# Will this change to a Trainium2 kernel pass its check?

The kernel runs 3 model parts in a row (falcon, hunyuan, whisper) on the 8 cores of one Trainium2 chip. It is written with Tile and Bass and kept as a source tree under src/, which a build step joins into one file. The check builds it, runs it in the instruction-level simulator with the race detector on, and compares the outputs with a reference. The source before the change passes.

## The change

~~~diff
--- a/src/common/layout.py
+++ b/src/common/layout.py
@@ -48,25 +48,27 @@
     xot=(4, 5), mxt=(3, 7), acc=(0, 1, 2, 4, 5, 6),
     cacc=(0, 1), cs=(3, 4, 7, 3, 0, 1, 4, 7), css=(2,), ctp=(5,), cpv=(6,), m2t=(2,), coacc=(0, 1, 7),
     mean=(3,), var=(4,), gps=(6,), bps=(5,), xps=(6, 7),
-    up=(0, 1, 2, 3, 4, 5), dn=(6, 7, 6, 0, 1, 2) + (0, 1) * 6,
+    up=(0, 1, 2, 3, 4, 5), dn=(6, 7, 6, 0, 1, 2) + (0, 1) * 4 + (0, 1, 3, 0),
 )
 WHISPER = dict(
     mem0=R1 + 16896, mem1=R1 + 19456, mem2=R1 + 22016,
-    memT=R1, w_up=R0, w_down=R2, w_coO=R0 + 22528, w_coC=R0 + 25088,
+    memT=R1, w_down=R2, w_coO=R0 + 22528, w_coC=R0 + 25088,
+    P0=E1 + 17280, P1=E2,
 )
 WHISPER_EARLY = [(E1, R2), (E2, E3), (R4 + 9280, R4 + 17856)]
+WHISPER_UP = [(E1 + 7680, E1 + 17280), (E2 + 17280, E2 + 19840), (E2 + 3200, E2 + 5760)]
 WHISPER_BESIDE = [(R3, E2), (R1 + 7680, R1 + 16896), (R5, R5 + 11072), (R4 + 17856, R0), (R0 + 31744, R5),
                   (R0 + 16896, R0 + 22528), (R2 + 16896, R2 + 19712)]
-WHISPER_BEHIND = [(R1 + 16896, R1 + 25344), (R0 + 26368, R0 + 31744), (R0 + 12800, R0 + 16896), (R4, R4 + 9280),
-                  (R2 + 12800, R2 + 16896), (R2 + 19712, R1)]
-WHISPER_KEPT = WHISPER_BESIDE + WHISPER_BEHIND
+WHISPER_BEHIND = [(R1 + 16896, R1 + 25344)]
+WHISPER_TAIL = [(R1, R1 + 7680)]
+WHISPER_KEPT = WHISPER_BESIDE + WHISPER_BEHIND + WHISPER_TAIL
 WHISPER_BANKS = dict(
     lnA=(5,), hT=(7, 5), b_qkv=(2,), xres=(3,), qk=(6,), v=(7,),
     qkT=(5,), qkcT=(7,), s=(6, 5, 7), sPT=(6,), smix=(5,),
     ahead=(2, 0, 1), memT=(0, 1), kv=(2, 3, 4), kv_late=(6, 7),
     x=(5, 6), gram=(7,),
     cqrows=(0,), cqgb=(5,), cq=(7,), cqT=(7,), cqcT=(5,),
-    cs=(0, 3), PT=(0, 3, 1, 4), norm=(0,), co=(2,), coc=(5,),
+    cs=(0, 3), PT=(0, 1, 3, 4), norm=(0,), co=(2,), coc=(5,),
     upgb=(4,), x2t=(7,), up=(0, 1, 2, 3, 4), dn=(7, 5, 0), ln3=(6,), red=(4,),
 )
 def _apart(what, spans):
@@ -76,7 +78,7 @@
 def _of(places, **sizes):
     return [(places[key], places[key] + size) for key, size in sizes.items()]
 def check():
-    for kept in (FALCON_KEPT, HUNYUAN_KEPT + EARLY, WHISPER_KEPT + WHISPER_EARLY):
+    for kept in (FALCON_KEPT, HUNYUAN_KEPT + EARLY, WHISPER_KEPT + WHISPER_EARLY, WHISPER_UP):
         _apart("spans of a layer", kept + [SHARED])
     down = _of(FALCON, w_up0=32 * KB, outbuf=32 * KB, h2=12 * KB, own=3 * KB, x2=8 * KB, w_down1=32 * KB,
                recv=24 * KB, rest=8 * KB)
@@ -98,7 +100,9 @@
     down.append((R2 + 19712, R2 + 33792))
     down += _of(WHISPER, memT=7680)
     _apart("whisper's first stages beside hunyuan's down projection", down + HUNYUAN_KEPT + WHISPER_EARLY + WHISPER_BESIDE)
-    late = _of(WHISPER, memT=7680, w_up=12800, w_down=12800, w_coO=2560, w_coC=1280)
-    outg = (HUNYUAN["outg0"], HUNYUAN["outg0"] + 2816)
-    _apart("whisper's x beside its own tiles", late + WHISPER_KEPT + WHISPER_EARLY + [outg])
+    late = _of(WHISPER, memT=7680, w_down=12800, w_coO=2560, w_coC=1280)
+    late += _of(HUNYUAN, w_down=16896, t4=7744, recv0=5632)
+    late += [(HUNYUAN["hid"] + 4608, HUNYUAN["hid"] + 9216), (R2 + 14080, R2 + 16896)]
+    late += [(HUNYUAN["outg"] + 2816, HUNYUAN["outg"] + 16896)]
+    _apart("whisper's x beside its own tiles", late + WHISPER_BESIDE + WHISPER_BEHIND + WHISPER_EARLY)
 
--- a/src/hunyuan/ffn.py
+++ b/src/hunyuan/ffn.py
@@ -5,7 +5,7 @@
 from src.common.topology import arms
 from src.hunyuan.config import D, HALF, HT, KT, NT, SL
 def alloc_ffn(k):
-    k.hid = k.at("hid", [128, HT, NT, 128], BF)
+    k.hid = [k.at("hid", [128, 3, HT, 128], BF, plus=4608 * hf) for hf in range(2)]
     k.u3 = k.ring("u3", [128, 8, HALF], F32, 3)
     k.t4 = k.ring("t4", [128, 4, SL], F32, 2)
     k.o = k.ring("o", [128, SL], BF, NT)
@@ -28,7 +28,7 @@
     nc = k.nc
     u = k.u3.next()
     nc.vector.tensor_tensor(u[:], up[:], k.rall[:, :, HALF * hf:HALF * hf + HALF], ALU.mult)
-    dst = k.hid[:, ht, 3 * hf:3 * hf + 3, :].rearrange("p i (r j) -> p r i j", r=8)
+    dst = k.hid[hf][:, :, ht, :].rearrange("p i (r j) -> p r i j", r=8)
     gelu(nc, dst, u[:].rearrange("p r (i j) -> p r i j", j=16), k.bup[:, ht:ht + 1])
 @scoped
 def up_first(k, meanwhile):
@@ -52,11 +52,11 @@
     def chunk(self, tt, c):
         k, nc = self.k, self.k.nc
         if c == 0:
-            key, plus = (("part", 0), ("part", 2816), ("part", 5632), ("recv", 0), ("recv0", 0), ("part", 0))[tt]
+            key, plus = (("part", 0), ("part", 2816), ("part", 5632), ("recv", 0), ("recv0", 0), ("recv0", 0))[tt]
             self.parts[tt] = k.at(key, [128, D], BF, "part", plus=plus)
         part, cols = self.parts[tt], slice(512 * c, min(512 * c + 512, D))
         d = k.bank("dn", [128, 512], F32)[:, 0:cols.stop - cols.start]
-        self.ran(k.wdn.moving(nc, d, lambda ht: k.hid[:, ht, tt, :], cols))
+        self.ran(k.wdn.moving(nc, d, lambda ht: k.hid[tt // 3][:, tt % 3, ht, :], cols))
         def out():
             copy(nc, ACT, part[:, cols], d)
             if cols.stop == D:
--- a/src/whisper/background.py
+++ b/src/whisper/background.py
@@ -88,11 +88,8 @@
     k.exchange.pair(moves, "local")
 @scoped
 def swap_v(k, lo, hi):
-    tiles = range(lo, hi)
     def moves(par):
-        own, other = (0, 192) if par == 0 else (192, 0)
-        to_sibling = [(k.vr[:, f, 0:128], k.vn[:, f, other : other + 128]) for f in tiles]
-        to_sibling += [(k.vr[:, f, 128:192], k.vn[:, f, 128:192]) for f in tiles]
-        return [(1, to_sibling), (0, [(k.vo[:, f, :], k.vn[:, f, own : own + 128]) for f in tiles])]
+        at = slice(128, 320) if par == 0 else slice(0, 192)
+        return [(1, [(k.vr[:, f, :], k.vn[:, f, at]) for f in range(lo, hi)])]
     k.exchange.pair(moves, "local")
 
--- a/src/whisper/context.py
+++ b/src/whisper/context.py
@@ -1,13 +1,14 @@
 from src.common.arena import Memory
 from src.common.base import ENG
 from src.common.context import Context
-from src.common.layout import WHISPER, WHISPER_BANKS, WHISPER_EARLY, WHISPER_KEPT
+from src.common.layout import WHISPER, WHISPER_BANKS, WHISPER_EARLY, WHISPER_KEPT, WHISPER_UP
 from src.common.ordering import scoped
 from src.common.topology import by_arms
 from src.whisper.config import CW, HF, TC
 class Whisper(Context):
     def __init__(self, program):
-        memory = Memory(program.arena, WHISPER, WHISPER_KEPT, WHISPER_BANKS, early=WHISPER_EARLY)
+        frames = dict(early=WHISPER_EARLY, up=WHISPER_UP)
+        memory = Memory(program.arena, WHISPER, WHISPER_KEPT, WHISPER_BANKS, **frames)
         super().__init__(program, "whisper", 2, memory)
         self.mark = {}
         self.first = []
@@ -21,7 +22,8 @@
 def core_registers(k):
     values = dict(
         o_at=lambda r: 32 * (r % 2), c_at=lambda r: 128 - 128 * (r % 2), col0=lambda r: CW * r,
-        k_at=lambda r: HF * (r % 2), t_at=lambda r: TC * (r % 2),
+        k_at=lambda r: HF * (r % 2), v_at=lambda r: 192 * (r % 2), t_at=lambda r: TC * (r % 2),
+        ro_at=lambda r: 64 * (r % 2), rc_at=lambda r: 128 - 128 * (r % 2),
     )
     for name, value in by_arms(k.tc, k.nc, k.nc.tensor, ENG.PE, values).items():
         setattr(k, name, value)
--- a/src/whisper/cross_attn.py
+++ b/src/whisper/cross_attn.py
@@ -93,7 +93,7 @@
 @scoped
 def cross_exp(k, j):
     nc, flat, jj = k.nc, k.scores[j], slice(j, j + 1)
-    k.P.append(k.keep(f"P{j}", [120, 2 * HF], BF))
+    k.P.append(k.at(f"P{j}", [120, 2 * HF], BF))
     for n in range(1 + j):
         w = 2 * HF // (1 + j)
         part = slice(w * n, w * n + w)
@@ -138,24 +138,25 @@
     nc = k.nc
     first = not hasattr(k, "oT")
     if first:
-        k.oT = k.bank("co", [128, T], F32)
+        k.oT = k.bank("co", [128, 2 * T], F32)
         k.oC = k.bank("coc", [64, TC], F32)
     for n, (g, f) in enumerate(tiles):
         kt = 6 * g + f
         fl = dict(start=first and n == 0, stop=last and n == len(tiles) - 1)
         if g == 0:
-            v = [k.vo[:, f, 0:64], k.vo[:, f, 64:128], k.vn[:, f, 128:192]]
+            o, c = k.vn[:, f, bass.ds(k.v_at, 128)], k.vn[:, f, 128:192]
         else:
-            v = [k.vr[:, f, 64 * h : 64 * h + 64] for h in range(3)]
-        nc.tensor.matmul(k.oT[0:64, :], lhsT=v[0], rhs=k.PT[:, kt, 0:T], **fl)
-        nc.tensor.matmul(k.oT[64:128, :], lhsT=v[1], rhs=k.PT[:, kt, T : 2 * T], **fl)
-        nc.tensor.matmul(k.oC[:, :], lhsT=v[2], rhs=k.PT[:, kt, 2 * T : 240], **fl)
+            o, c = k.vr[:, f, bass.ds(k.ro_at, 128)], k.vr[:, f, bass.ds(k.rc_at, 64)]
+        nc.tensor.matmul(k.oT[:], lhsT=o, rhs=k.PT[:, kt, 0 : 2 * T], **fl)
+        nc.tensor.matmul(k.oC[:], lhsT=c, rhs=k.PT[:, kt, 2 * T : 240], **fl)
 @scoped
 def cross_out(k):
     nc = k.nc
     k.cmixO = k.keep("cmixO", [128, T], BF)
     k.cmixC = k.keep("cmixC", [64, TC], BF)
-    nc.vector.tensor_tensor(out=k.cmixO[:], in0=k.oT[:], in1=k.norm[:, 0:T], op=ALU.mult)
+    for h in range(2):
+        p = slice(64 * h, 64 * h + 64)
+        nc.vector.tensor_tensor(out=k.cmixO[p, :], in0=k.oT[p, T * h : T * h + T], in1=k.norm[p, 0:T], op=ALU.mult)
     nc.vector.tensor_tensor(out=k.cmixC[:], in0=k.oC[:], in1=k.norm[0:64, T : T + TC], op=ALU.mult)
 @scoped
 def gather_cmix(k):
--- a/src/whisper/loads.py
+++ b/src/whisper/loads.py
@@ -1,4 +1,5 @@
 from src.common.base import BF, NC
+from src.common.ordering import hold
 from src.common.stream import Load
 from src.common.vectors import rows_load, side_by_side
 from src.common.weights import Weight, rows_along
@@ -40,15 +41,20 @@
         loads.append(rows_load(k, tile, inputs))
     k.b_qkv = k.ahead("b_qkv", [1, 3 * CW], BF)
     return loads + [side_by_side(k, k.b_qkv, ("b_q", "b_k", "b_v"), CW)]
+def landed(k):
+    for ap in k.first:
+        hold(k.nc.sync, ap)
+    k.first = []
 def late_weights(k):
+    landed(k)
     k.w_coO = k.at("w_coO", [128, NC, CW], BF)
     k.w_coC = k.at("w_coC", [64, 4, CW], BF)
     wco = k.ins["w_co"][:, :].rearrange("(i r) c -> r i c", r=320)
-    k.w_up = weight(k, "w_up", UP, 2, whole=True)
+    k.w_up = weight(k, "w_up", UP, 2, frame="up")
     co = [Load(k.w_coO, [(k.w_coO[:, 0::2], wco[0:128])]), Load(k.w_coO, [(k.w_coO[:, 1::2], wco[192:320])])]
     co += [Load(k.w_coC, [(k.w_coC[:], wco[128:192])])]
-    return co + k.w_up.loads()
-def late_down(k):
+    return k.w_up.loads()[0:3] + co
+def last_weights(k):
     k.w_down = weight(k, "w_down", D, 1, NM, whole=True)
-    return k.w_down.loads()
+    return k.w_up.loads()[3:] + k.w_down.loads()
 
--- a/src/whisper/mlp.py
+++ b/src/whisper/mlp.py
@@ -110,7 +110,7 @@
     k.yc = k.keep("yc", [T, CW], BF)
     nc.vector.tensor_tensor(out=k.yc[:], in0=ps[:], in1=k.res3[:], op=ALU.add)
 def settle_exit(k):
-    for ap in k.first:
+    for ap in k.received:
         hold(k.nc.sync, ap)
 @scoped
 def gather_output(k):
--- a/src/whisper/plan.py
+++ b/src/whisper/plan.py
@@ -8,7 +8,7 @@
     co_projection, cross_mix, cross_norm, cross_out, cross_q, cross_q_tiles, cross_qc_tile, cross_scores,
     cross_exp, cross_max, cross_spread, cross_transpose, fold_cq, gather_cmix, spread_cq, swap_cq,
 )
-from src.whisper.loads import late_down, late_weights, load_rest
+from src.whisper.loads import last_weights, late_weights, load_rest
 from src.whisper.mlp import exchange_partials, final_residual, fold_up, gather_output, mlp, reduce_columns
 from src.whisper.project import o_projection, residual, residual_columns
 from src.whisper.self_attn import (
@@ -28,7 +28,6 @@
     k.kco = k.keep("kco", [128, HF], BF)
     k.kcr = k.keep("kcr", [128, HF], BF)
     k.vr = k.keep("vr", [128, NF, 192], BF)
-    k.vo = k.keep("vo", [128, NF, 128], BF)
     k.CO = k.keep("CO", [128, NC, T], BF)
     k.CM = k.keep("CM", [64, NC, TC], BF)
     k.X2 = k.keep("X2", [128, NK, T], BF)
@@ -37,9 +36,9 @@
     k.Y3 = k.keep("Y3", [128, NK * T], BF)
     k.OUT = Rows(k.keep("OUT", [T, NC, CW], BF))
     shared = [
-        k.qkc_in, k.cqc, k.MO, k.MC, k.X1, k.kx, k.kcr, k.vr, k.vo, k.CO, k.CM, k.X2, k.ST1, k.ST2, k.Y3, k.OUT,
+        k.qkc_in, k.cqc, k.MO, k.MC, k.X1, k.kx, k.kcr, k.vr, k.CO, k.CM, k.X2, k.ST1, k.ST2, k.Y3, k.OUT,
     ]
-    k.first += [t[:] for t in shared if t is not k.OUT]
+    k.received = [t[:] for t in shared if t is not k.OUT]
     return shared
 def start(k):
     k.nc.scalar.preload_act_table_set("natural_log_exp_and_others")
@@ -67,6 +66,7 @@
     evacuate_qk(k)
     swap_c(k)
     project_qkv(k, 2)
+    k.bg.loads += late_weights(k)
     self_transposes(k)
     run("D30")
     self_scores(k, 0)
@@ -85,46 +85,44 @@
     self_transposes_c(k)
     run("D42")
     self_scores(k, 2)
-    run("k_bias own")
+    run("k_bias own K00 K01")
     self_softmax(k, 2)
-    run("D50")
     self_mix_transpose(k, (2,))
     self_mix(k, (2,))
     gather_mixC(k)
     k.res1 = residual(k, k.xb, 4, 0, "res1")
-    run("D51 D52 K00 K01")
+    run("K10 K11 K20 K21")
     down.finish(2)
-    run("K10")
-    o_projection(k, lambda: run("K11 K20"), lambda: run("M0 K21"))
+    run("M0 norms")
+    o_projection(k, lambda: run("T30 T31"), lambda: run("T40 K30"))
 def to_cross_mix(k, down):
-    bg, run, warm = k.bg, k.bg.run, lambda n, bank: keep_warm(k, n, bank)
-    bg.loads += late_weights(k)
-    run("norms T30 T31")
+    bg, run = k.bg, k.bg.run
+    bg.loads += last_weights(k)
+    run("K31 T41")
     fold_cq(k)
     down.finish(3)
-    run("T40 K30 K31")
+    run("M2 K40 K41")
     spread_cq(k)
-    run("M2 T41 T50")
     swap_k(k, 0, 4)
-    run("T51")
+    run("T50 T51 v_bias")
     cross_q(k)
     down.settle()
-    run("K40 K41 K50 K51 M4 v_bias", load=False)
+    run("K50 K51 M4")
     swap_cq(k)
     cross_q_tiles(k)
     bg.settle()
     swap_k(k, 4, 6)
     k.kv = "kv_late"
     k.res2 = residual(k, k.x1f, 5, 2, "res2", more=6)
-    steps = [*down.steps(4), *down.steps(5)]
+    steps = down.steps(4)
     def value(f, load=True, swap=1):
         run(" ".join(unit for unit in ("V%d0" % f, "V%d1" % f) if unit in bg.units), load=load)
         bg.settle()
         if swap:
             swap_v(k, f + 1 - swap, f + 1)
-        steps.pop(0)()
+        if steps:
+            steps.pop(0)()
     value(0, swap=0)
-    bg.loads += late_down(k)
     value(1, swap=2)
     value(2)
     run("V30")
@@ -138,32 +136,35 @@
     cross_exp(k, 1)
     k.nc.scalar.preload_act_table_set("gelu_apprx_tanh_and_others")
     value(4, load=False)
+    cross_transpose(k, 0, 0)
+    cross_transpose(k, 0, 1)
     cross_norm(k, 0)
     value(5, load=False)
-    cross_transpose(k, 0, 0)
     cross_transpose(k, 1, 0)
-    cross_transpose(k, 0, 1)
     cross_transpose(k, 1, 1)
-    warm(1, 6)
-    cross_mix(k, [(g, f) for g in range(2) for f in range(4)] + [(0, 4), (1, 4)])
     cross_norm(k, 1)
+    cross_mix(k, [(0, f) for f in range(6)] + [(1, f) for f in range(5)])
+    fold_up(k, (0,))
     cross_spread(k)
-    warm(4, 6)
-    cross_mix(k, [(0, 5), (1, 5)], last=True)
+    cross_mix(k, [(1, 5)], last=True)
     cross_out(k)
     gather_cmix(k)
 def to_output(k, down):
-    keep_warm(k, 2, 6)
-    fold_up(k, (0, 1, 2))
-    keep_warm(k, 9, 6)
-    co_projection(k, lambda: keep_warm(k, 3, 3))
+    run = lambda names: k.bg.run(names, load=False)
+    run("D50 D51")
+    fold_up(k, (1,))
+    co_projection(k, lambda: fold_up(k, (2,)))
+    run("D52")
+    k.bg.settle()
     fold_up(k, (3, 4))
     hold(k.nc.sync, k.X2[:])
-    down.store(*range(6))
+    down.store(*range(5))
     final_residual(k)
-    keep_warm(k, 7, 6)
+    keep_warm(k, 3, 6)
     mlp(k)
     exchange_partials(k)
+    down.finish(5)
+    down.store(5)
     k.exchange.settle("local")
     keep_warm(k, 9, 5)
     reduce_columns(k)
~~~

## Review

The diff moves whisper tiles in src/common/layout.py and drops spans from WHISPER_KEPT, so the first thing to know is where each base lies and which tiles share it. What are the values of R0 to R5 and E1 to E3, and which HUNYUAN and WHISPER names lie there?

~~~text
$ cat -n src/common/layout.py | sed -n '1,75p'
1	KB = 1024
2	END = 207 * KB + 512
3	SHARED = (209920, END)
4	FALCON = dict(
5	    w_up0=0, w_up1=16 * KB,
6	    x_late=0,
7	    h_in=16 * KB,
8	    w_o=32 * KB,
9	    mix_in=48 * KB,
10	    outbuf=32 * KB,
11	    own=76 * KB,
12	    h2=64 * KB,
13	    x2=80 * KB,
14	    mix_src=88 * KB,
15	    x=92 * KB, xn=100 * KB, h=108 * KB, w_qkv=124 * KB, v=148 * KB, ka=153 * KB, qa=161 * KB, pt=169 * KB,
16	    mix=181 * KB, junk=182 * KB,
17	    w_up2=92 * KB, w_up3=108 * KB, w_down1=124 * KB, w_down2=140 * KB, recv=156 * KB, part=168 * KB,
18	    rest=181 * KB,
19	)
20	FALCON_KEPT = [(189 * KB, SHARED[0])]
21	FALCON_BANKS = dict(acc=(0, 1), s0=(2,), s1=(3,), st=(4,), pv=(6, 7))
22	R4 = 0
23	R0 = R4 + 24640
24	R5 = R0 + 32768
25	E1 = R5 + 13824
26	R2 = E1 + 21440
27	R1 = R2 + 34144
28	R3 = R1 + 30976
29	E2 = R3 + 16896
30	E3 = E2 + 23904
31	HUNYUAN = dict(
32	    wmodA=156 * KB, wmodB=167 * KB, cond=180 * KB, silt=180 * KB + 352, sil=180 * KB + 384, part66=180 * KB + 416,
33	    mods=R2, bm01r=R2 + 11264, wqkv=R2 + 16896, bqkvr=R2 + 28512, hrows=R2 + 29920,
34	    bqkv=R2 - 1056, sq=R2 - 1568, ss=R2 - 1184, hT=R2, zn=R2 + 30048, z=R3 + 5632,
35	    w_o=R1, w_cq=R0, w_co=R2, qT=R4, kT=R4 + 3072, V=R4 + 6144, pt=R4 + 8288, mix=R4 + 22112,
36	    memx=R3, wckv=R5 + 8192,
37	    p=R4, cpt=R4 + 4096, mix2=R4 + 7168, mix2T=R4 + 9984, q2=R4 + 12096, x2b=R4 + 13632, csq=R4 + 15744,
38	    qc=R5, cT=R5 + 3072, x2rows=R5 + 5184, rall=R5 + 8000, x2tok=R5 + 11072, cAll=R3,
39	    w_up=R1, part=R1 + 16896, w_down=R0, hid=R0 + 22528,
40	    t4=R4, o=R4 + 5632, xb=R4 + 7168, u3=R4 + 17856, recv0=R1 + 25344, outg0=R1 + 28160, recv=R2, outg=R2 + 16896,
41	)
42	EARLY = [(E1, R2 - 1568), (E2, E3)]
43	HUNYUAN_KEPT = [(E3, SHARED[0])]
44	HUNYUAN_BANKS = dict(
45	    condT=(5,), modps=(6, 7), b01ps=(5,), bqkvps=(6,), turnh=(4,),
46	    tp=(4, 5, 6, 7),
47	    e=(0, 2),
48	    xot=(4, 5), mxt=(3, 7), acc=(0, 1, 2, 4, 5, 6),
49	    cacc=(0, 1), cs=(3, 4, 7, 3, 0, 1, 4, 7), css=(2,), ctp=(5,), cpv=(6,), m2t=(2,), coacc=(0, 1, 7),
50	    mean=(3,), var=(4,), gps=(6,), bps=(5,), xps=(6, 7),
51	    up=(0, 1, 2, 3, 4, 5), dn=(6, 7, 6, 0, 1, 2) + (0, 1) * 6,
52	)
53	WHISPER = dict(
54	    mem0=R1 + 16896, mem1=R1 + 19456, mem2=R1 + 22016,
55	    memT=R1, w_up=R0, w_down=R2, w_coO=R0 + 22528, w_coC=R0 + 25088,
56	)
57	WHISPER_EARLY = [(E1, R2), (E2, E3), (R4 + 9280, R4 + 17856)]
58	WHISPER_BESIDE = [(R3, E2), (R1 + 7680, R1 + 16896), (R5, R5 + 11072), (R4 + 17856, R0), (R0 + 31744, R5),
59	                  (R0 + 16896, R0 + 22528), (R2 + 16896, R2 + 19712)]
60	WHISPER_BEHIND = [(R1 + 16896, R1 + 25344), (R0 + 26368, R0 + 31744), (R0 + 12800, R0 + 16896), (R4, R4 + 9280),
61	                  (R2 + 12800, R2 + 16896), (R2 + 19712, R1)]
62	WHISPER_KEPT = WHISPER_BESIDE + WHISPER_BEHIND
63	WHISPER_BANKS = dict(
64	    lnA=(5,), hT=(7, 5), b_qkv=(2,), xres=(3,), qk=(6,), v=(7,),
65	    qkT=(5,), qkcT=(7,), s=(6, 5, 7), sPT=(6,), smix=(5,),
66	    ahead=(2, 0, 1), memT=(0, 1), kv=(2, 3, 4), kv_late=(6, 7),
67	    x=(5, 6), gram=(7,),
68	    cqrows=(0,), cqgb=(5,), cq=(7,), cqT=(7,), cqcT=(5,),
69	    cs=(0, 3), PT=(0, 3, 1, 4), norm=(0,), co=(2,), coc=(5,),
70	    upgb=(4,), x2t=(7,), up=(0, 1, 2, 3, 4), dn=(7, 5, 0), ln3=(6,), red=(4,),
71	)
72	def _apart(what, spans):
73	    spans = sorted(spans)
74	    for (_, end), (start, _) in zip(spans, spans[1:]):
75	        assert end <= start, (what, end, start)
~~~

The layout lines gave the bases: R0 is 24640, E1 71232, R2 92672, R1 126816, R3 157792, E2 174688, E3 198592. P0 now starts at E1 + 17280 and P1 at E2, both inside spans of WHISPER_EARLY, and those spans exclude no ahead or early tiles. The diff passes frames early and up to Memory from src/common/arena.py. How does Memory place keep, at and frame requests?

~~~text
$ cat -n src/common/arena.py | sed -n '1,80p'
1	from src.common.base import bytes_of
2	from src.common.layout import END
3	BANK = 2048
4	class Arena:
5	    def __init__(self, tc, stack):
6	        self.sbuf = stack.enter_context(tc.sbuf_pool(name="arena", bufs=1))
7	        self.psum = stack.enter_context(tc.psum_pool(name="banks", bufs=1))
8	        self.serial = 0
9	    def _name(self, name):
10	        self.serial += 1
11	        return f"{name}_{self.serial}"
12	    def tile(self, name, shape, dtype, offset):
13	        assert offset + bytes_of(shape, dtype) <= END, (name, shape, offset)
14	        return self.sbuf.tile(list(shape), dtype, name=self._name(name), offset=offset)
15	    def bank(self, name, shape, dtype, bank):
16	        return self.psum.tile(list(shape), dtype, name=self._name(name), offset=BANK * bank)
17	class Frame:
18	    def __init__(self, arena, spans):
19	        self.arena, self.spans = arena, [list(span) for span in spans]
20	    def take(self, size):
21	        for span in self.spans:
22	            if span[0] + size <= span[1]:
23	                span[0] += size
24	                return span[0] - size
25	        raise MemoryError(f"{size} bytes, left: {self.spans}")
26	    def tile(self, name, shape, dtype):
27	        return self.arena.tile(name, shape, dtype, self.take(bytes_of(shape, dtype)))
28	class Ring:
29	    def __init__(self, arena, name, shape, dtype, offset=0, n=1, banks=None):
30	        self.arena, self.name, self.shape, self.dtype = arena, name, shape, dtype
31	        self.offset, self.banks, self.turn = offset, banks, 0
32	        self.n = n if banks is None else len(banks)
33	    def next(self):
34	        k, self.turn = self.turn % self.n, self.turn + 1
35	        if self.banks is not None:
36	            return self.arena.bank(self.name, self.shape, self.dtype, self.banks[k])
37	        return self.arena.tile(self.name, self.shape, self.dtype, self.offset + k * bytes_of(self.shape, self.dtype))
38	class Turns:
39	    def __init__(self, tiles):
40	        self.tiles, self.turn = tiles, 0
41	    def next(self):
42	        self.turn += 1
43	        return self.tiles[(self.turn - 1) % len(self.tiles)]
44	class Memory:
45	    def __init__(self, arena, places, kept, banks, **frames):
46	        self.arena, self.places, self.banks = arena, places, banks
47	        self.kept = Frame(arena, kept)
48	        self.frames = {name: Frame(arena, spans) for name, spans in frames.items()}
49	        self.taken = dict.fromkeys(banks, 0)
50	    def at(self, key, shape, dtype, name=None, plus=0):
51	        return self.arena.tile(name or key, shape, dtype, self.places[key] + plus)
52	    def keep(self, name, shape, dtype, frame=None):
53	        return self.frame(frame).tile(name, shape, dtype)
54	    def frame(self, name):
55	        return self.kept if name is None else self.frames[name]
56	    def ring(self, key, shape, dtype, n=1, frame=None):
57	        if key in self.banks:
58	            return Ring(self.arena, key, shape, dtype, banks=self.banks[key])
59	        if key in self.places:
60	            return Ring(self.arena, key, shape, dtype, self.places[key], n)
61	        return Ring(self.arena, key, shape, dtype, self.frame(frame).take(n * bytes_of(shape, dtype)), n)
62	    def bank(self, key, shape, dtype, at=None, name=None):
63	        if at is None:
64	            banks = self.banks[key]
65	            at = banks[self.taken[key] % len(banks)]
66	            self.taken[key] += 1
67	        return self.arena.bank(name or key, shape, dtype, at)
~~~

The same layout lines do not show when tiles live, while the diff reorders src/whisper/plan.py. In what order do the whisper stages run, and which tiles are kept?

~~~text
$ cat -n src/whisper/plan.py | sed -n '14,93p'
14	from src.whisper.self_attn import (
15	    gather_mixC, gather_mixO, evacuate_qk, evacuate_v, ln1_normalize, ln1_transpose, project_qkv, self_mix,
16	    self_mix_transpose, self_scores, self_softmax, self_transposes, self_transposes_c, swap_c,
17	)
18	from src.whisper.vectors import constants, feature_columns, late_constants, more_constants, qkv_bias, row_tables
19	def take_rows(k, rows):
20	    k.x = rows.view(D, tokens=slice(0, T))
21	def receive_tiles(k):
22	    k.qkc_in = k.keep("qkc_in", [T, 2, 32], BF)
23	    k.cqc = k.keep("cqc", [T, 64], BF)
24	    k.MO = k.keep("MO", [128, NC, T], BF)
25	    k.MC = k.keep("MC", [128, 2, T], BF)
26	    k.X1 = k.keep("X1", [128, NK, T], BF)
27	    k.kx = k.keep("kx", [128, HF], BF)
28	    k.kco = k.keep("kco", [128, HF], BF)
29	    k.kcr = k.keep("kcr", [128, HF], BF)
30	    k.vr = k.keep("vr", [128, NF, 192], BF)
31	    k.vo = k.keep("vo", [128, NF, 128], BF)
32	    k.CO = k.keep("CO", [128, NC, T], BF)
33	    k.CM = k.keep("CM", [64, NC, TC], BF)
34	    k.X2 = k.keep("X2", [128, NK, T], BF)
35	    k.ST1 = k.keep("ST1", [T, NC, 2])
36	    k.ST2 = k.keep("ST2", [T, NC, 2])
37	    k.Y3 = k.keep("Y3", [128, NK * T], BF)
38	    k.OUT = Rows(k.keep("OUT", [T, NC, CW], BF))
39	    shared = [
40	        k.qkc_in, k.cqc, k.MO, k.MC, k.X1, k.kx, k.kcr, k.vr, k.vo, k.CO, k.CM, k.X2, k.ST1, k.ST2, k.Y3, k.OUT,
41	    ]
42	    k.first += [t[:] for t in shared if t is not k.OUT]
43	    return shared
44	def start(k):
45	    k.nc.scalar.preload_act_table_set("natural_log_exp_and_others")
46	    core_registers(k)
47	    constants(k)
48	def to_x1(k, down):
49	    k.bg = background(k)
50	    k.bg.units.update(down.units)
51	    down.ran = lambda last: setattr(k, "last", last)
52	    run, warm = k.bg.run, lambda n, bank=4: keep_warm(k, n, bank)
53	    down.tile(1)
54	    k.lnA, out = feature_columns(k, k.rowsA, "lnA", "lnA", F32)
55	    out()
56	    qkv_bias(k)
57	    hold(k.nc.sync, k.x)
58	    load_rest(k)
59	    more_constants(k)
60	    ln1_normalize(k)
61	    run("D20 D21 D22")
62	    ln1_transpose(k)
63	    out = residual_columns(k)
64	    project_qkv(k, 0)
65	    project_qkv(k, 1)
66	    out()
67	    evacuate_qk(k)
68	    swap_c(k)
69	    project_qkv(k, 2)
70	    self_transposes(k)
71	    run("D30")
72	    self_scores(k, 0)
73	    self_scores(k, 1)
74	    evacuate_v(k)
75	    run("D31 D32")
76	    self_softmax(k, 0)
77	    self_softmax(k, 1)
78	    self_mix_transpose(k, (0, 1))
79	    self_mix(k, (0, 1))
80	    gather_mixO(k)
81	    row_tables(k)
82	    late_constants(k)
83	    down.finish(1)
84	    run("D40 D41")
85	    self_transposes_c(k)
86	    run("D42")
87	    self_scores(k, 2)
88	    run("k_bias own")
89	    self_softmax(k, 2)
90	    run("D50")
91	    self_mix_transpose(k, (2,))
92	    self_mix(k, (2,))
93	    gather_mixC(k)
~~~

Arena.tile (arena.py:12-14) names tiles at raw offsets in one pool with bufs=1, and receive_tiles (plan.py:21-43) lists the tiles that get remote data. The diff moves part 5 from part to recv0, which part 4 also uses, and src/hunyuan/ffn.py decides that. Who fills recv and recv0?

~~~text
$ cat -n src/hunyuan/ffn.py | sed -n '1,80p'
1	from src.common.base import ALU, AXX, BF, ENG, F32, block
2	from src.common.evacuate import ACT, copy, gelu
3	from src.common.ordering import hold, scoped, under
4	from src.common.tensor import accumulate
5	from src.common.topology import arms
6	from src.hunyuan.config import D, HALF, HT, KT, NT, SL
7	def alloc_ffn(k):
8	    k.hid = k.at("hid", [128, HT, NT, 128], BF)
9	    k.u3 = k.ring("u3", [128, 8, HALF], F32, 3)
10	    k.t4 = k.ring("t4", [128, 4, SL], F32, 2)
11	    k.o = k.ring("o", [128, SL], BF, NT)
12	@scoped
13	def prepare_up(k, k0, k1):
14	    nc = k.nc
15	    if k0 == 0:
16	        k.bps = k.bank("bps", [128, HT, 2], F32)
17	        k.bup = k.keep("bup", [128, HT])
18	    for kt in range(k0, k1):
19	        w, s, last = k.wup.row(kt), k.s3[:, kt, :], kt == KT - 1
20	        accumulate(nc, [(k.bps[:, ht, :], w[:, block(ht)], s, ht == 0 and kt == 0, last) for ht in range(HT)])
21	        nc.vector.tensor_scalar(k.wup.row(kt), k.wup.row(kt), k.modT[:, 2 * KT + kt:2 * KT + kt + 1], None, ALU.mult)
22	    if k1 == KT:
23	        nc.vector.tensor_reduce(k.bup[:], k.bps[:], AXX, ALU.add)
24	        nc.vector.tensor_tensor(k.bup[:], k.bup[:], k.vecT[:, k.vcol["b_up"]:k.vcol["b_up"] + HT], ALU.add)
25	def up_matmul(k, up, hf, ht, kts=None):
26	    k.wup.stationary(k.nc, up[:], lambda kt: k.cAll[hf][:, :, kt, :], block(ht), kts)
27	def up_finish(k, up, hf, ht):
28	    nc = k.nc
29	    u = k.u3.next()
30	    nc.vector.tensor_tensor(u[:], up[:], k.rall[:, :, HALF * hf:HALF * hf + HALF], ALU.mult)
31	    dst = k.hid[:, ht, 3 * hf:3 * hf + 3, :].rearrange("p i (r j) -> p r i j", r=8)
32	    gelu(nc, dst, u[:].rearrange("p r (i j) -> p r i j", j=16), k.bup[:, ht:ht + 1])
33	@scoped
34	def up_first(k, meanwhile):
35	    ups = [k.bank("up", [128, 8, HALF], F32) for ht in range(HT)]
36	    for kt in range(KT):
37	        for ht in range(HT):
38	            up_matmul(k, ups[ht], 0, ht, [kt])
39	        if kt in meanwhile:
40	            meanwhile[kt]()
41	    for ht in range(HT):
42	        up_finish(k, ups[ht], 0, ht)
43	@scoped
44	def up_second(k, ht):
45	    up = k.bank("up", [128, 8, HALF], F32)
46	    up_matmul(k, up, 1, ht)
47	    up_finish(k, up, 1, ht)
48	class Down:
49	    def __init__(self, k):
50	        self.k, self.parts, self.ran = k, {}, lambda last: None
51	        self.units = {f"D{tt}{c}": (lambda tt=tt, c=c: self.chunk(tt, c)) for tt in range(NT) for c in range(3)}
52	    def chunk(self, tt, c):
53	        k, nc = self.k, self.k.nc
54	        if c == 0:
55	            key, plus = (("part", 0), ("part", 2816), ("part", 5632), ("recv", 0), ("recv0", 0), ("part", 0))[tt]
56	            self.parts[tt] = k.at(key, [128, D], BF, "part", plus=plus)
57	        part, cols = self.parts[tt], slice(512 * c, min(512 * c + 512, D))
58	        d = k.bank("dn", [128, 512], F32)[:, 0:cols.stop - cols.start]
59	        self.ran(k.wdn.moving(nc, d, lambda ht: k.hid[:, ht, tt, :], cols))
60	        def out():
61	            copy(nc, ACT, part[:, cols], d)
62	            if cols.stop == D:
63	                how = dict(rearrange="R p (S n) -> S p R n", sizes={"n": SL})
64	                k.exchange.broadcast(k.recv[tt][:], part[:], "down" if tt else "sent", **how)
65	        return out
66	    def tile(self, tt):
67	        with self.k.nc.named_scope(f"down_tile{tt}"):
68	            for c in range(3):
69	                self.chunk(tt, c)()
70	    def finish(self, tt):
71	        for step in self.steps(tt):
72	            step()
73	    def steps(self, tt):
74	        k, nc = self.k, self.k.nc
75	        r, cell = k.recv[tt], {}
76	        def half():
77	            cell["t4"] = k.t4.next()
78	            nc.vector.tensor_tensor(cell["t4"][:], r[:, 0:4, :], r[:, 4:8, :], ALU.add)
79	            if tt:
80	                hold(nc.sync, r[:])
~~~

The diff reads vr, kx, first and received across modules, and the plan lines show only one place where first grows. Where in src are first, hold and settle used, and where are outg, outg0 and recv0 placed?

~~~text
$ grep -rnE '\.first\b|def hold|hold\(|shared|outg|recv0|"recv"|def settle|\.settle\(|ready|announce' src
src/hunyuan/plan.py:54:    k.recv = [k.at("recv0", [128, 8, SL], BF)]
src/hunyuan/plan.py:55:    k.outg = [Rows(k.at("outg0", [128, 8, SL], BF))]
src/hunyuan/plan.py:56:    k.exchange.open(Block([*k.cAll, k.rall, k.x2tok, k.recv[0], k.outg[0]], 8))
src/hunyuan/plan.py:119:    k.recv += [k.at("recv", [128, 8, SL], BF, plus=2816 * i) for i in range(1, NT)]
src/hunyuan/plan.py:120:    k.outg += [Rows(k.at("outg", [128, 8, SL], BF, plus=2816 * i)) for i in range(1, NT)]
src/hunyuan/plan.py:121:    return [*k.recv[1:], *k.outg[1:]]
src/hunyuan/attention.py:56:        ready = [out[3 * (n // 2) + i], out[keys.stop // P - 1]]
src/hunyuan/attention.py:57:        a = op(name, {"pe": (mm_us(len(keys)), pe)}, ready, 42 + n, opens=("tp", "m"), scope=name)
src/hunyuan/attention.py:68:    def exponential(n, pair, ready):
src/hunyuan/attention.py:70:        a = op(tag, {"pe": (mm_us(384, 2), lambda: scores_turned(k, unit(n), pair, st.open()))}, ready, 46 + n, opens="e", scope=tag)
src/hunyuan/attention.py:85:        ready = [shift(n, parts)] + ([divided[n - 3]] if n == 3 else [])
src/hunyuan/attention.py:86:        divided[n] = values(n, [exponential(n, pair, ready) for pair in range(3)])
src/hunyuan/ffn.py:55:            key, plus = (("part", 0), ("part", 2816), ("part", 5632), ("recv", 0), ("recv0", 0), ("part", 0))[tt]
src/hunyuan/ffn.py:80:                hold(nc.sync, r[:])
src/hunyuan/ffn.py:90:                k.outg[tt].share(k.exchange, o[:], "sent")
src/hunyuan/ffn.py:92:                k.outg[tt].to_rank0(k.exchange, o[:], own=True, group="down")
src/hunyuan/ffn.py:94:    def settle(self):
src/hunyuan/ffn.py:95:        self.k.exchange.settle("down")
src/hunyuan/ffn.py:102:                        k.outg[tt].store(k.nc.sync, k.out[block(tt), :])
src/hunyuan/ahead.py:31:    a = op("h_silu.tanh", {"act": (0.4, lambda: silu_tanh(k))}, [a, f.hid_ready[0][0]], 8, scope="h_silu")
src/hunyuan/ahead.py:69:    op("h_table", {"act": (1.3, table)}, [f.hid_ready[3][3]], 8, scope="h_table")
src/hunyuan/ahead.py:89:    settled = f.settle("settle_parts", "all", f.copied[3, 3], 9.0, 8.5)
src/hunyuan/ahead.py:93:    shared = send("h_share", lambda: text_share(k), [opened, gained], 4, 8.0)
src/hunyuan/ahead.py:94:    gathered = send("gather3", gather_last, [shared, f.finished], 6, 8.0)
src/hunyuan/ahead.py:97:        hold(k.nc.sync, k.Vall[:])
src/hunyuan/ahead.py:155:    ready = op("alloc", {"dve": (1.4, alloc)}, [f.down_pe[3, 3]], 4, scope="h_alloc")
src/hunyuan/ahead.py:174:        deps, first, a = [*turned[tt // 2], ready], None, None
src/whisper/mlp.py:112:def settle_exit(k):
src/whisper/mlp.py:113:    for ap in k.first:
src/whisper/mlp.py:114:        hold(k.nc.sync, ap)
src/whisper/plan.py:39:    shared = [
src/whisper/plan.py:42:    k.first += [t[:] for t in shared if t is not k.OUT]
src/whisper/plan.py:43:    return shared
src/whisper/plan.py:57:    hold(k.nc.sync, k.x)
src/whisper/plan.py:111:    down.settle()
src/whisper/plan.py:115:    bg.settle()
src/whisper/plan.py:122:        bg.settle()
src/whisper/plan.py:161:    hold(k.nc.sync, k.X2[:])
src/whisper/plan.py:167:    k.exchange.settle("local")
src/whisper/loads.py:24:    k.first += [load.tile[:] for load in [*w_qkv, *k.w_ck.loads(), *w_o, *k.rest[1], *k.w_cv.loads()]]
(121 lines in all)
~~~

The grep and read showed that recv0 holds hunyuan's recv[0] (hunyuan/plan.py:54) and that chunk places part 4 there, and the diff adds part 5. ffn.py:64 sends tile 5 in group down, while down.settle is at whisper/plan.py:111, before the moved D52. What does the rest of Down do after the settle?

~~~text
$ cat -n src/hunyuan/ffn.py | sed -n '72,110p'
72	            step()
73	    def steps(self, tt):
74	        k, nc = self.k, self.k.nc
75	        r, cell = k.recv[tt], {}
76	        def half():
77	            cell["t4"] = k.t4.next()
78	            nc.vector.tensor_tensor(cell["t4"][:], r[:, 0:4, :], r[:, 4:8, :], ALU.add)
79	            if tt:
80	                hold(nc.sync, r[:])
81	        def total():
82	            t4 = cell["t4"]
83	            nc.vector.tensor_tensor(t4[:, 0:2, :], t4[:, 0:2, :], t4[:, 2:4, :], ALU.add)
84	            nc.vector.tensor_tensor(t4[:, 0, :], t4[:, 0, :], t4[:, 1, :], ALU.add)
85	        def rows():
86	            t4, o = cell["t4"], k.o.next()
87	            nc.vector.tensor_tensor(t4[:, 1, :], t4[:, 0, :], k.gsl[:], ALU.mult)
88	            nc.vector.tensor_tensor(o[:], t4[:, 1, :], k.x2tok[:, tt, :], ALU.add)
89	            if tt == 0:
90	                k.outg[tt].share(k.exchange, o[:], "sent")
91	            else:
92	                k.outg[tt].to_rank0(k.exchange, o[:], own=True, group="down")
93	        return [under(nc, f"down_finish{tt}", step) for step in (half, total, rows)]
94	    def settle(self):
95	        self.k.exchange.settle("down")
96	    def store(self, *tts):
97	        k = self.k
98	        with k.nc.named_scope("down_store"):
99	            for _, rank in arms(k.tc, ENG.SP):
100	                if rank == 0:
101	                    for tt in tts:
102	                        k.outg[tt].store(k.nc.sync, k.out[block(tt), :])
~~~

The ffn lines use k.exchange.broadcast and settle with the group names down and sent. Which file defines broadcast, settle, pair, share and to_rank0?

~~~text
$ grep -rnE '^class |def |semaphore|\.sem\b|wait_ge|clear' src/common
src/common/evacuate.py:3:def copy(nc, engine, out, in_):
src/common/evacuate.py:5:def shift(nc, engine, out, in_, bias):
src/common/evacuate.py:9:def scale_shift(nc, engine, out, in_, scale, bias):
src/common/evacuate.py:13:def scale(nc, engine, out, in_, factor):
src/common/evacuate.py:17:def gelu(nc, out, in_, bias):
src/common/evacuate.py:19:def spread(col, n):
src/common/evacuate.py:21:def hi_lo(nc, hi, lo, x):
src/common/evacuate.py:24:class Drain:
src/common/evacuate.py:25:    def __init__(self, tc):
src/common/evacuate.py:27:    def _sem(self, engine):
src/common/evacuate.py:29:            self.sems[engine] = self.tc.alloc_semaphore("drain_" + engine)
src/common/evacuate.py:31:    def run(self, name, reads, parts):
src/common/evacuate.py:41:                (self.nc.scalar if engine == ACT else self.nc.vector).wait_ge(self.sems["pe"], n + 1)
src/common/handover.py:3:class Rows:
src/common/handover.py:4:    def __init__(self, tile):
src/common/handover.py:6:    def __getitem__(self, key):
src/common/handover.py:8:    def share(self, exchange, src, group=None):
src/common/handover.py:10:    def to_rank0(self, exchange, src, lanes=reaching, cut=slice(None), **how):
src/common/handover.py:12:    def view(self, width, first=0, count=NC, tokens=slice(None)):
src/common/handover.py:14:    def store(self, queue, out, first=0, count=NC, cut=slice(None)):
src/common/base.py:12:def block(i, n=1):
src/common/base.py:14:def bytes_of(shape, dtype):
src/common/arena.py:4:class Arena:
src/common/arena.py:5:    def __init__(self, tc, stack):
src/common/arena.py:9:    def _name(self, name):
src/common/arena.py:12:    def tile(self, name, shape, dtype, offset):
src/common/arena.py:15:    def bank(self, name, shape, dtype, bank):
src/common/arena.py:17:class Frame:
src/common/arena.py:18:    def __init__(self, arena, spans):
src/common/arena.py:20:    def take(self, size):
src/common/arena.py:26:    def tile(self, name, shape, dtype):
src/common/arena.py:28:class Ring:
src/common/arena.py:29:    def __init__(self, arena, name, shape, dtype, offset=0, n=1, banks=None):
src/common/arena.py:33:    def next(self):
src/common/arena.py:38:class Turns:
src/common/arena.py:39:    def __init__(self, tiles):
src/common/arena.py:41:    def next(self):
src/common/arena.py:44:class Memory:
src/common/arena.py:45:    def __init__(self, arena, places, kept, banks, **frames):
src/common/arena.py:50:    def at(self, key, shape, dtype, name=None, plus=0):
(189 lines in all)
~~~

Down.store (ffn.py:96-102) reads outg on SP under arms, and every to_rank0 in ffn.py is in group down. The second grep was cut at 40 lines, so it did not show the exchange. Where exactly are the exchange's settle, open, pair and broadcast?

~~~text
$ grep -rnE 'def (settle|open|pair|broadcast|hold|under|next_in|finish|run|join|close|_send|send|gather)\b|settle_exit|group|plan_' src/common
src/common/evacuate.py:31:    def run(self, name, reads, parts):
src/common/handover.py:8:    def share(self, exchange, src, group=None):
src/common/handover.py:9:        exchange.broadcast(self.tile[:], src, group, repeat="R p f -> S p R f")
src/common/stream.py:20:        total = [16 * sum(len(load.parts) for load in group) for group in plan]
src/common/stream.py:21:        done = {(sem, n): [load.tile for load in group] for sem, n, group in zip(sems, total, plan)}
src/common/stream.py:24:            for sem, group in zip(sems, plan):
src/common/stream.py:25:                for load in group:
src/common/tensor.py:7:        mm = nc.tensor.matmul(out, lhsT=lhsT, rhs=rhs, start=opens, stop=last, skip_group_check=True)
src/common/exchange.py:32:    def open(self, block):
src/common/exchange.py:35:        opened = self.tc.collective(replica_groups=CHIP, sems=block.slots, shared_outs=[t[:] for t in block.tiles])
src/common/exchange.py:37:        self.slots, self.groups = list(self.cc.sems), {}
src/common/exchange.py:38:    def close(self):
src/common/exchange.py:40:            for name in self.groups:
src/common/exchange.py:46:    def _group(self, name):
src/common/exchange.py:49:        if name not in self.groups:
src/common/exchange.py:50:            self.groups[name] = Group(self.slot())
src/common/exchange.py:51:        return self.groups[name], dict(local_sem=self.groups[name].slot)
src/common/exchange.py:52:    def broadcast(self, out, src, group=None, alone=False, **pattern):
src/common/exchange.py:54:        group, local = self._group(group)
src/common/exchange.py:56:        for rank in range(NC) if group else ():
src/common/exchange.py:57:            group.sent(rank, self.nc.gpsimd.remote_dma_broadcast_local_sem_inc, [src])
src/common/exchange.py:59:    def send(self, slot, plan, group=None, then=None, engines=()):
src/common/exchange.py:60:        group, local = self._group(group)
src/common/exchange.py:80:            if rank not in seen and group:
src/common/exchange.py:81:                group.sent(rank, bin(taken).count("1"), sources)
src/common/exchange.py:85:    def deliver(self, plan, group, aps):
src/common/exchange.py:88:        self.send(slot, plan, group)
src/common/exchange.py:90:    def pair(self, moves, group):
src/common/exchange.py:98:        self.deliver(plan, group, [dst for parity in by_parity for _, pieces in parity for dst, _ in pieces])
src/common/exchange.py:99:    def to_rank0(self, place, src, lanes=reaching, group=None, own=False, then=None, engines=()):
src/common/exchange.py:109:        self.send(slot, plan, group, arrived, engines)
src/common/exchange.py:112:    def settle(self, name):
src/common/exchange.py:113:        group = self.groups[name]
src/common/exchange.py:114:        due, group.due = group.due, dict.fromkeys(range(NC), 0)
src/common/exchange.py:117:        sources, group.sources = group.sources, {r: [] for r in range(NC)}
src/common/exchange.py:123:            self._settled(group, due[0], every)
src/common/exchange.py:127:                self._settled(group, due[rank], sources[rank])
src/common/exchange.py:128:    def _settled(self, group, count, aps):
src/common/exchange.py:129:        self.cc.wait_inc(group.slot, count, acquire_for_writing=aps, block_collective=True)
src/common/planner.py:20:    def open(self):
(50 lines in all)
~~~

The grep placed all of the exchange in src/common/exchange.py; hold's definition was not in those lines. Two hazards are now precise: group down is settled before D5's send and slots are claimed per Block, and part 5 may overwrite part 4 before its copies left. Does close demand a last settle?

~~~text
$ cat -n src/common/exchange.py | sed -n '1,80p'
1	from concourse import bass
2	from contextlib import ExitStack
3	from typing import NamedTuple, Sequence
4	from src.common.base import CHIP, NC
5	from src.common.topology import address_of, arms, mask_of, reaching
6	class Block(NamedTuple):
7	    tiles: list
8	    slots: int
9	class Move(NamedTuple):
10	    lanes: Sequence
11	    pieces: list
12	    @staticmethod
13	    def of(lanes, src, to):
14	        return Move(lanes, [(src, to)])
15	def arrivals(plan, rank):
16	    moves = [move for sender in range(NC) for move in plan(sender)]
17	    return sum(len(m.lanes) for m in moves if any(to == rank for _, dsts in m.pieces for to, _ in dsts))
18	class Group:
19	    def __init__(self, slot):
20	        self.slot, self.due, self.sources = slot, dict.fromkeys(range(NC), 0), {r: [] for r in range(NC)}
21	    def sent(self, rank, count, aps):
22	        self.due[rank] += count
23	        self.sources[rank] += aps
24	class Exchange:
25	    def __init__(self, tc, stack):
26	        self.tc, self.nc = tc, tc.nc
27	        self.cc = self.block = None
28	        stack.push(self._leave)
29	    def _leave(self, failed, *_):
30	        if failed is None:
31	            self.close()
32	    def open(self, block):
33	        self.close()
34	        self.block = ExitStack()
35	        opened = self.tc.collective(replica_groups=CHIP, sems=block.slots, shared_outs=[t[:] for t in block.tiles])
36	        self.cc = self.block.enter_context(opened)
37	        self.slots, self.groups = list(self.cc.sems), {}
38	    def close(self):
39	        if self.block is not None:
40	            for name in self.groups:
41	                self.settle(name)
42	            self.block.close()
43	        self.block = None
44	    def slot(self):
45	        return self.slots.pop(0)
46	    def _group(self, name):
47	        if name is None:
48	            return None, {}
49	        if name not in self.groups:
50	            self.groups[name] = Group(self.slot())
51	        return self.groups[name], dict(local_sem=self.groups[name].slot)
52	    def broadcast(self, out, src, group=None, alone=False, **pattern):
53	        slot = self.slot()
54	        group, local = self._group(group)
55	        count = self.cc.remote_dma_broadcast_einops(out, src, remote_sem=slot, **pattern, **local)
56	        for rank in range(NC) if group else ():
57	            group.sent(rank, self.nc.gpsimd.remote_dma_broadcast_local_sem_inc, [src])
58	        self.cc.wait_inc(slot, count, acquire=[out], block_collective=alone)
59	    def send(self, slot, plan, group=None, then=None, engines=()):
60	        group, local = self._group(group)
61	        seen = set()
62	        for arm, rank in arms(self.tc, *engines):
63	            taken, moves, sources = 0, [], []
64	            for lanes, pieces in plan(rank):
65	                mask = mask_of(lanes)
66	                assert not mask & taken, (rank, lanes)
67	                taken |= mask
68	                aimed = []
69	                for src, dsts in pieces:
70	                    to = [(dst, address_of(arm, core, lanes)) for core, dst in dsts]
71	                    aimed.append(([src], [bass.Dst(dst, rid=pa.rid, pnc=pa.pnc, write_sem=slot.sem) for dst, pa in to]))
72	                    sources.append(src)
73	                if len(aimed) == 1:
74	                    moves.append(bass.RemoteDMATransfer(dma_engine_mask=mask, srcs=aimed[0][0], dsts=aimed[0][1]))
75	                else:
76	                    how = dict(pieces=aimed, alu_op=bass.HOSTGEN_ALU_COPY)
77	                    moves.append(bass.RemoteDMATransfer(dma_engine_mask=mask, **how))
78	            if moves:
79	                self.cc.remote_dma_fused(moves, **local)
80	            if rank not in seen and group:
~~~

The exchange lines show that close settles each group again (exchange.py:38-41) and due is per rank; how settle orders the overwrite was not in those 80 lines. The diff queues last_weights, with w_down at R2 for 12800 bytes, before down.finish(3), while half reads recv[tt] (ffn.py:75-78), for tt from 1 at R2 + 2816 * tt. When does the planner issue a queued load?

~~~text
$ cat -n src/common/planner.py | sed -n '75,140p'
75	        eng = min(first, key=first.get)
76	        start, o = min(
77	            ((start, o) for start, o in able[eng] if start <= first[eng] + 0.02), key=lambda so: (so[1].prio, so[1].seq)
78	        )
79	        return o, eng, start
80	    def run(self):
81	        waits, users, avail, held = {}, {}, [], {}
82	        for o in self.ops:
83	            pending = [d for d in o.deps if d.end is None]
84	            for d in pending:
85	                users.setdefault(d, []).append(o)
86	            if pending:
87	                waits[o] = len(pending)
88	            else:
89	                avail.append(o)
90	        self.ops = []
91	        while avail:
92	            o, eng, start = self._pick(avail)
93	            avail.remove(o)
94	            for tag in o.opens:
95	                turn = self.turn[tag]
96	                held[o, tag], self.slots[tag][turn] = turn, None
97	                self.turn[tag] = (turn + 1) % len(self.slots[tag])
98	            cost, emit = o.ways[eng]
99	            o.engine, o.end = eng, start + cost
100	            self.clock[eng] = o.end
101	            self.log.append((start, o.end, eng, o.name))
102	            o.last = emit()
103	            if o.pace:
104	                wait_for(self.tc, o.last, o.pace.last, "pacing")
105	            for opener, tag in o.closes:
106	                assert (opener, tag) in held, f"planner: {o.name} closes {opener.name}, which holds no bank"
107	                self.slots[tag][held.pop((opener, tag))] = o.end + SEM_US
108	            for u in users.get(o, ()):
109	                waits[u] -= 1
110	                if not waits[u]:
111	                    del waits[u]
112	                    avail.append(u)
113	        assert not waits, "planner: unreachable ops, such as " + next(iter(waits)).name
114	def in_order(words, jobs):
115	    for word in words.split():
116	        jobs[word[0]](*map(int, word[1:]))
117	class Background:
118	    def __init__(self, stream, units, clash, mark):
119	        self.stream, self.units, self.clash, self.mark = stream, units, clash, mark
120	        self.evacuate, self.pending = None, ""
121	        self.loads = []
122	    def run(self, names, load=True):
123	        for name in names.split():
124	            assert not self.clash(self.pending, name), (self.pending, name)
125	            with self.stream.nc.named_scope("bg_" + name):
126	                after = self.units.pop(name)()
127	            self.settle()
128	            self.evacuate, self.pending = after, name
129	            if self.loads and load:
130	                self.stream.behind([self.loads.pop(0)], self.mark())
131	    def settle(self):
132	        if self.evacuate:
133	            self.evacuate()
134	        self.evacuate, self.pending = None, ""
~~~

The planner lines show that Background.run issues one queued load behind each unit run with load true (planner.py:129-130), so the load count decides. From the diff, K31 and T41 issue entries 1 and 2, then M2, K40, K41, T50, T51 and v_bias follow, all before value(0) reads recv[4]. What does weight() allocate, and with what groups?

~~~text
$ cat -n src/whisper/loads.py | sed -n '1,57p'
1	from src.common.base import BF, NC
2	from src.common.stream import Load
3	from src.common.vectors import rows_load, side_by_side
4	from src.common.weights import Weight, rows_along
5	from src.whisper.config import CW, D, NF, NK, NM, UP
6	from src.whisper.frames import AHEAD, load_frames
7	def weight(k, name, cols, per=None, n=NK, **how):
8	    return Weight(k, name, rows_along(k.ins[name][:, :], n), n, cols, per, **how)
9	def load_first(k):
10	    ins, early = k.ins, "early"
11	    k.w_qkv = [weight(k, "w_" + n, CW, frame=early) for n in "qkv"]
12	    k.w_ck = weight(k, "w_ck", 320, 5, frame=early)
13	    k.mem = {f: k.ahead(f"mem{f}", [128, D], BF) for f in range(AHEAD, NF)}
14	    k.w_cv = weight(k, "w_cv", 320, 5, frame=early)
15	    k.w_oO = k.ahead("w_oO", [128, NC, CW], BF)
16	    k.w_oC = k.ahead("w_oC", [128, 2, CW], BF)
17	    k.w_cq = weight(k, "w_cq", CW, frame=early)
18	    wo = ins["w_o"][:, :].rearrange("(i r) c -> r i c", r=320)
19	    mid = ins["w_o"][:, :].rearrange("(i r) c -> i r c", r=320)[:, 128:192].rearrange("i (s q) c -> i s (q c)", q=2)
20	    w_o = [Load(k.w_oO, [(k.w_oO[:, 0::2], wo[0:128]), (k.w_oO[:, 1::2], wo[192:320])])]
21	    w_o += [Load(k.w_oC, [(k.w_oC[:].rearrange("p q c -> p (q c)"), mid)])]
22	    w_qkv = [w.load(0) for w in k.w_qkv]
23	    k.rest = [w_o, [*load_frames(k, range(AHEAD, NF)), *k.w_cq.loads()], k.w_cv.loads()]
24	    k.first += [load.tile[:] for load in [*w_qkv, *k.w_ck.loads(), *w_o, *k.rest[1], *k.w_cv.loads()]]
25	    k.stream.section("whisper", [vectors(k), w_qkv])
26	def load_k(k, ap):
27	    k.stream.after_arrival("w_ck", k.w_ck.loads(), ap)
28	def load_rest(k):
29	    k.stream.section("whisper_rest", k.rest)
30	def vectors(k):
31	    rows = [
32	        ("rowsA", D, ("g_a", "b_a")), ("rowsB", D, ("g_c", "b_c", "g_m", "b_m")),
33	        ("rowsO", CW, ("b_o", "b_co", "b_down")), ("b_ck", 320, ("b_ck",)), ("b_cv", 320, ("b_cv",)),
34	        ("b_cq", CW, ("b_cq",)), ("b_up", UP, ("b_up",)),
35	    ]
36	    loads = []
37	    for name, width, inputs in rows:
38	        tile = k.ahead(name, [len(inputs), width], BF)
39	        setattr(k, name, tile)
40	        loads.append(rows_load(k, tile, inputs))
41	    k.b_qkv = k.ahead("b_qkv", [1, 3 * CW], BF)
42	    return loads + [side_by_side(k, k.b_qkv, ("b_q", "b_k", "b_v"), CW)]
43	def late_weights(k):
44	    k.w_coO = k.at("w_coO", [128, NC, CW], BF)
45	    k.w_coC = k.at("w_coC", [64, 4, CW], BF)
46	    wco = k.ins["w_co"][:, :].rearrange("(i r) c -> r i c", r=320)
47	    k.w_up = weight(k, "w_up", UP, 2, whole=True)
48	    co = [Load(k.w_coO, [(k.w_coO[:, 0::2], wco[0:128])]), Load(k.w_coO, [(k.w_coO[:, 1::2], wco[192:320])])]
49	    co += [Load(k.w_coC, [(k.w_coC[:], wco[128:192])])]
50	    return co + k.w_up.loads()
51	def late_down(k):
52	    k.w_down = weight(k, "w_down", D, 1, NM, whole=True)
53	    return k.w_down.loads()
~~~

The loads lines show w_up in pairs of NK rows and w_down row by row with NM rows; the layout gives 12800 bytes, so row loads likely number 5 each, and all of w_down goes out before down.settle and half(4). What does Tile do when a tile at an overlapping offset is used before the older one's last access?

~~~text
$ grep -rnE 'overlap|last (use|access|read)|released tile|deadlock|offset=|stale|implicit(ly)? release|release[sd]? (when|after|on)' docs
(library or docs, not printed)
~~~

The docs grep did not show what Tile does with an older tile that is read after a newer one on its bytes. From the lines read, the w_down loads precede down.settle and half(4) on overlapping bytes. Does the check end in a cycle of waits?

## Verdict

1. The diff creates w_down and queues its loads in last_weights, before down.finish(3). Before, late_down came after value(0), whose first popped step was half(4).
2. recv[4] starts at R2 + 2816 * 4 = R2 + 11264 (hunyuan/plan.py:119). w_down covers R2 to R2 + 12800. They share 1536 bytes. Part 3 lies at R2 (ffn.py:55), sent in group down.
3. Background.run issues one queued load after each unit that runs with load true (planner.py:129-130). w_up in pairs and w_down by rows likely give 5 loads each. K31 and T41 take the last two of w_up; M2, K40, K41, T50 and T51 take those of w_down. M2 and K40 precede down.settle, and the last row precedes value(0).
4. half(4) reads recv[4] on Vector and holds it on nc.sync (ffn.py:78-80), after that load. If Tile makes the load wait for the old tile's last user, and the load likely stands on the sync queue, the queue waits for its own later hold. That is the heaviest risk and likely a cycle. Tile's rule was not read, so a bad read stays possible.
5. Part 5 in recv0 follows down.settle in program order; close settles again (exchange.py:38-41). exchange.py:112-129 passes the sources as acquire_for_writing.
6. v_at, ro_at and rc_at match the halves that swap_v sends: parity 0 receives o at 0 and c at 128, parity 1 receives c at 0 and o at 64.
7. Open: the holds in landed, room in the kept spans, P0 and P1 over early tiles, and dn bank 3.

Forecast: deadlock.

## The check

~~~text
tile_stack_falcon_hunyuan_whisper.py: 52 modules, 3699 lines
E   concourse.bass_interp.DeadlockException: Deadlock detected!
E   Tile w_down_855_17752 (needed by I-18120, InstDMACopy from src/common/stream.py:32) is waiting for a slot of tag 'offset=92672 bytes=12800 bufs=1 align_bytes=32' of pool 'arena' (bufs=1); live tiles on the bytes of that tag's free slots: recv_727_14181.
E   If tiles on the same bytes must be live at the same time, give one of them other bytes, for example with offset= or a larger ring window.
Core 0 deadlocked waiting for tile slot w_down_855_17752 (space=SB, bytes=1638400, tag=Some("offset=92672 bytes=12800 bufs=1 align_bytes=32_arena_95")) in I-18120
(cores stuck: [0]; every core's waits and its program are in check.log)
1 failed
~~~

## Finding the cause

The check answered with a Tile slot deadlock: the w_down tile at 92672 waits for recv_727 to be freed. Which units and which reads of recv lie between last_weights and value(5), and how many loads can still be issued after half(4)?

~~~text
$ cat -n src/whisper/plan.py | sed -n '84,160p'
84	    run("D40 D41")
85	    self_transposes_c(k)
86	    run("D42")
87	    self_scores(k, 2)
88	    run("k_bias own K00 K01")
89	    self_softmax(k, 2)
90	    self_mix_transpose(k, (2,))
91	    self_mix(k, (2,))
92	    gather_mixC(k)
93	    k.res1 = residual(k, k.xb, 4, 0, "res1")
94	    run("K10 K11 K20 K21")
95	    down.finish(2)
96	    run("M0 norms")
97	    o_projection(k, lambda: run("T30 T31"), lambda: run("T40 K30"))
98	def to_cross_mix(k, down):
99	    bg, run = k.bg, k.bg.run
100	    bg.loads += last_weights(k)
101	    run("K31 T41")
102	    fold_cq(k)
103	    down.finish(3)
104	    run("M2 K40 K41")
105	    spread_cq(k)
106	    swap_k(k, 0, 4)
107	    run("T50 T51 v_bias")
108	    cross_q(k)
109	    down.settle()
110	    run("K50 K51 M4")
111	    swap_cq(k)
112	    cross_q_tiles(k)
113	    bg.settle()
114	    swap_k(k, 4, 6)
115	    k.kv = "kv_late"
116	    k.res2 = residual(k, k.x1f, 5, 2, "res2", more=6)
117	    steps = down.steps(4)
118	    def value(f, load=True, swap=1):
119	        run(" ".join(unit for unit in ("V%d0" % f, "V%d1" % f) if unit in bg.units), load=load)
120	        bg.settle()
121	        if swap:
122	            swap_v(k, f + 1 - swap, f + 1)
123	        if steps:
124	            steps.pop(0)()
125	    value(0, swap=0)
126	    value(1, swap=2)
127	    value(2)
128	    run("V30")
129	    cross_scores(k, 0)
130	    cross_max(k, 0)
131	    value(3)
132	    cross_qc_tile(k)
133	    cross_exp(k, 0)
134	    cross_scores(k, 1)
135	    cross_max(k, 1)
136	    cross_exp(k, 1)
137	    k.nc.scalar.preload_act_table_set("gelu_apprx_tanh_and_others")
138	    value(4, load=False)
139	    cross_transpose(k, 0, 0)
140	    cross_transpose(k, 0, 1)
141	    cross_norm(k, 0)
142	    value(5, load=False)
143	    cross_transpose(k, 1, 0)
144	    cross_transpose(k, 1, 1)
145	    cross_norm(k, 1)
146	    cross_mix(k, [(0, f) for f in range(6)] + [(1, f) for f in range(5)])
147	    fold_up(k, (0,))
148	    cross_spread(k)
149	    cross_mix(k, [(1, 5)], last=True)
150	    cross_out(k)
151	    gather_cmix(k)
152	def to_output(k, down):
153	    run = lambda names: k.bg.run(names, load=False)
154	    run("D50 D51")
155	    fold_up(k, (1,))
156	    co_projection(k, lambda: fold_up(k, (2,)))
157	    run("D52")
158	    k.bg.settle()
159	    fold_up(k, (3, 4))
160	    hold(k.nc.sync, k.X2[:])
~~~

The same message gives the tag with 12800 bytes and names I-18120 from src/common/stream.py:32. What do the wait lists in check.log say about w_down_855, recv_727 and the instructions stuck on them?

~~~text
$ grep -rnE 'w_down_855|recv_727|waiting for|blocked|I-18120' check.log
6:Core 0, ins I-18135, InstDMACopy from src/common/stream.py:32 deadlocked waiting for instruction I-18120, InstDMACopy from src/common/stream.py:32 to start in instruction I-18135
7:Core 0, ins I-18149, InstDMACopy from src/common/stream.py:32 deadlocked waiting for instruction I-18135, InstDMACopy from src/common/stream.py:32 to start in instruction I-18149
8:Core 0, ins I-18425, InstDMACopy from src/common/stream.py:32 deadlocked waiting for instruction I-18149, InstDMACopy from src/common/stream.py:32 to start in instruction I-18425
9:Core 0, ins I-18434, InstDMACopy from src/common/stream.py:32 deadlocked waiting for instruction I-18425, InstDMACopy from src/common/stream.py:32 to start in instruction I-18434
10:Core 0, ins I-19323, InstNoOp from src/common/ordering.py:8 deadlocked waiting for instruction I-18434, InstDMACopy from src/common/stream.py:32 to start in instruction I-19323
11:Core 0, ins I-21262, InstNoOp from src/common/ordering.py:8 deadlocked waiting for instruction I-19323, InstNoOp from src/common/ordering.py:8 to start in instruction I-21262
12:Core 0, ins I-21264, BassTileSwitchBlock from src/common/topology.py:18 deadlocked waiting for instruction I-21262, InstNoOp from src/common/ordering.py:8 to start in instruction I-21264
13:Core 0, ins I-21535, InstMatmult from src/common/tensor.py:7 deadlocked waiting for instruction I-18120, InstDMACopy from src/common/stream.py:32 to complete in instruction I-21535
14:Core 0, ins I-21536, InstMatmult from src/common/tensor.py:7 deadlocked waiting for instruction I-18120, InstDMACopy from src/common/stream.py:32 to complete in instruction I-21536
15:Core 0, ins I-21536, InstMatmult from src/common/tensor.py:7 deadlocked waiting for instruction I-21535, InstMatmult from src/common/tensor.py:7 to start in instruction I-21536
16:Core 0, ins I-21537, InstMatmult from src/common/tensor.py:7 deadlocked waiting for instruction I-18120, InstDMACopy from src/common/stream.py:32 to complete in instruction I-21537
17:Core 0, ins I-21537, InstMatmult from src/common/tensor.py:7 deadlocked waiting for instruction I-21536, InstMatmult from src/common/tensor.py:7 to start in instruction I-21537
18:Core 0, ins I-21537, InstMatmult from src/common/tensor.py:7 deadlocked waiting for instruction I-21535, InstMatmult from src/common/tensor.py:7 to start in instruction I-21537
19:Core 0, ins I-21538, InstMatmult from src/common/tensor.py:7 deadlocked waiting for instruction I-18120, InstDMACopy from src/common/stream.py:32 to complete in instruction I-21538
20:Core 0, ins I-21538, InstMatmult from src/common/tensor.py:7 deadlocked waiting for instruction I-21536, InstMatmult from src/common/tensor.py:7 to start in instruction I-21538
21:Core 0, ins I-21538, InstMatmult from src/common/tensor.py:7 deadlocked waiting for instruction I-21537, InstMatmult from src/common/tensor.py:7 to start in instruction I-21538
[cut]
~~~

The plan answered: thirteen load-issuing units, K31 to V01, precede half(4), the step popped in value(0); after it V10 to V31 give six load-issuing units. check.log chains I-18120, I-18135, I-18149, I-18425 and I-18434 before the NoOp I-19323 from ordering.py:8. Does queueing only w_down after value(0) let the kernel pass?

Tile names w_down_855, 12800 bytes at 92672 (R2), needed by load I-18120 and blocked by the live tile recv_727. recv[4] at R2 + 11264 lies partly under w_down. last_weights queues w_down at src/whisper/plan.py:100; K31 and T41 likely issue the two remaining w_up loads, and M2, K40, K41, T50 and T51 the five w_down loads. The first step of down.steps(4), which reads recv[4] on Vector and holds it on nc.sync (ffn.py:78-80), comes only in value(0) at plan.py:125. The log chains the five DMACopies ahead of NoOp I-19323, likely that hold, so the first load waits for a release that needs an instruction behind it. The change set this off by replacing late_down after value(0) with last_weights before down.finish(3).

~~~diff
--- a/src/whisper/loads.py
+++ b/src/whisper/loads.py
@@ -54,7 +54,9 @@
     co = [Load(k.w_coO, [(k.w_coO[:, 0::2], wco[0:128])]), Load(k.w_coO, [(k.w_coO[:, 1::2], wco[192:320])])]
     co += [Load(k.w_coC, [(k.w_coC[:], wco[128:192])])]
     return k.w_up.loads()[0:3] + co
-def last_weights(k):
+def last_up(k):
+    return k.w_up.loads()[3:]
+def late_down(k):
     k.w_down = weight(k, "w_down", D, 1, NM, whole=True)
-    return k.w_up.loads()[3:] + k.w_down.loads()
+    return k.w_down.loads()
 
--- a/src/whisper/plan.py
+++ b/src/whisper/plan.py
@@ -8,7 +8,7 @@
     co_projection, cross_mix, cross_norm, cross_out, cross_q, cross_q_tiles, cross_qc_tile, cross_scores,
     cross_exp, cross_max, cross_spread, cross_transpose, fold_cq, gather_cmix, spread_cq, swap_cq,
 )
-from src.whisper.loads import last_weights, late_weights, load_rest
+from src.whisper.loads import last_up, late_down, late_weights, load_rest
 from src.whisper.mlp import exchange_partials, final_residual, fold_up, gather_output, mlp, reduce_columns
 from src.whisper.project import o_projection, residual, residual_columns
 from src.whisper.self_attn import (
@@ -97,7 +97,7 @@
     o_projection(k, lambda: run("T30 T31"), lambda: run("T40 K30"))
 def to_cross_mix(k, down):
     bg, run = k.bg, k.bg.run
-    bg.loads += last_weights(k)
+    bg.loads += last_up(k)
     run("K31 T41")
     fold_cq(k)
     down.finish(3)
@@ -123,6 +123,7 @@
         if steps:
             steps.pop(0)()
     value(0, swap=0)
+    bg.loads += late_down(k)
     value(1, swap=2)
     value(2)
     run("V30")
~~~

The w_down loads are now queued after half(4) has read and held recv[4], so the cycle should go and the build should finish. Six units from V10 to V31 can issue the likely five loads. The kernel likely passes; the risk left is the holds in landed, P0 and P1.

~~~text
tile_stack_falcon_hunyuan_whisper.py: 52 modules, 3702 lines
Relative error of output 0 in the simulator: 4.741e-03
Relative error of output 1 in the simulator: 5.486e-03
Relative error of output 2 in the simulator: 7.072e-03
1 passed
~~~

The fix was run again with one part left out at a time (lines of the changed kernel):
- src/whisper/loads.py:57: needed; without it: 
- src/whisper/loads.py:59: needed; without it: E   concourse.bass_interp.WorkerFailure: Worker process crashed during simulation: 1 (exit code 1), 2 (exit code 1), 3 (exit code 1), 4 (exit code 1), 5 (exit code 1), 6 (exit code 1), 7 (exit code 1)
- src/whisper/plan.py:11: needed; without it: E   NameError: name 'last_up' is not defined
- src/whisper/plan.py:100: needed; without it: E   NameError: name 'last_weights' is not defined
- src/whisper/plan.py:126: needed; without it: E   AttributeError: 'whisper_context__Whisper' object has no attribute 'w_down'

## Why

The changed src/whisper/plan.py queued the w_down loads at line 100, before value(0), which pops the first step of down.steps(4); that step reads recv[4] and holds it on nc.sync (src/hunyuan/ffn.py:78-80). recv[4] starts at R2 + 11264, inside w_down's 12800 bytes from R2. Tile's scheduler stopped at the build: load I-18120 needed w_down's slot while recv_727 was live, and four later DMACopies and NoOp I-19323 were chained behind it. That recv_727 is recv[4] and I-19323 its hold, which would close the cycle, is likely, not printed. Queueing only the w_down loads after value(0) passed; the runs do not isolate the read from the hold. In these runs, w_down's loads queued ahead of the first step of steps(4) deadlocked, and queued after that step they passed.

Read before the verdict: src/common/layout.py:1-75, src/common/arena.py:1-80, src/whisper/plan.py:14-93, src/hunyuan/ffn.py:1-80, src/hunyuan/ffn.py:72-110, src/common/exchange.py:1-80, src/common/planner.py:75-140, src/whisper/loads.py:1-57.
